# Will this change to a Trainium2 kernel pass its check?

The kernel runs 3 model parts in a row (whispe, codegen350, persimmon) on the 8 cores of one Trainium2 chip. It is written with Tile and Bass and kept as a source tree under src/, which a build step joins into one file. The check builds it, runs it in the instruction-level simulator with the race detector on, and compares the outputs with a reference. The source before the change passes.

## The change

~~~diff
--- a/src/codegen350/mlp.py
+++ b/src/codegen350/mlp.py
@@ -1,5 +1,5 @@
 from src.common.arena import Banks
-from src.common.env import ACT, BF16, F32, P, RANKS
+from src.common.env import ACT, ALU, BF16, F32, P, RANKS
 from src.common.hot import Hot, hidden_jobs
 from src.common.mlp import Partial, hidden, total
 from src.codegen350 import config as C
@@ -26,13 +26,10 @@
         st, x = self.st, self.env.exchange
         yield from self.sum.add([(st.w_o[:, 0, :], st.mix[:, _cols(self.b)])], False, True)
         x.scatter(x.inbox.parts[self.b][:], self.part[:].rearrange("p s f -> p (s f)"))
-def finish(env, st, y0, b, bank):
-    own = slice(b * C.BLOCK, (b + 1) * C.BLOCK)
+def finish(env, st, b, bank):
     ps = env.arena.bank(bank, [P, C.KT, C.BLOCK], F32, "c_sum")
-    total(env, ps[:], env.exchange.inbox.parts[b][:].rearrange("p r (k i) -> p r k i", i=C.BLOCK), env.consts.ident, [y0[:, :, own]])
-    for ct in range(C.KT):
-        env.bias.onto_features("c.b_down", ps[:, ct, :], ct, True)
-    env.nc.vector.tensor_copy(st.y1[:, :, own], ps[:])
+    total(env, ps[:], env.exchange.inbox.parts[b][:].rearrange("p r (k i) -> p r k i", i=C.BLOCK), env.consts.ident)
+    env.nc.vector.tensor_tensor(st.y1[:, :, b * C.BLOCK : (b + 1) * C.BLOCK], ps[:], st.resid[:, b, :, :], op=ALU.add)
 def rows_out(env, st, bank):
     nc, y1 = env.nc, env.exchange.inbox.y1
     ps = env.arena.bank(bank, [C.OWN, C.DIM], BF16, "c_rows")
--- a/src/codegen350/norm_in.py
+++ b/src/codegen350/norm_in.py
@@ -1,4 +1,4 @@
-from src.common.env import F32, P
+from src.common.env import ALU, F32, P
 from src.common.norms import norm_columns
 from src.codegen350 import config as C
 def norm_in(env, st, pool, y0, b, bank):
@@ -6,4 +6,6 @@
     sums = env.arena.bank(bank, [P, 2, C.BLOCK], F32, "c_ln")
     send = lambda _: env.exchange.gather(box.h[b][:].rearrange("p r k i -> p r (k i)"), st.h_own[:, b, :, :].rearrange("p k i -> p (k i)"))
     yield from norm_columns(env, pool, sums, {0: st.h_own[:, b, :, :]}, x, x, C.EPS, send)
+    bias = st.cols.col("b_down").unsqueeze(2).broadcast_to([P, C.KT, C.BLOCK])
+    env.nc.gpsimd.tensor_tensor(st.resid[:, b, :, :], x, bias, op=ALU.add)
 
--- a/src/codegen350/setup.py
+++ b/src/codegen350/setup.py
@@ -10,8 +10,7 @@
     st = State()
     w = lambda n: env.ins["codegen350_" + n]
     sec = env.stream.section("codegen_small")
-    st.rows, st.spans = load_rows(const, sec, {k: w(k) for k in ("g_a", "b_a", "b_up")}, "c", None)
-    env.bias.add_load(sec, "c.b_down", w("b_down"), None)
+    st.rows, st.spans = load_rows(const, sec, {k: w(k) for k in ("g_a", "b_a", "b_up", "b_down")}, "c", None)
     st.tables = {}
     for n in ("cos", "sin"):
         st.tables[n] = const.tile([P, C.TT, C.ROTATED // 2], BF16, name=f"{n}_rows")
@@ -61,6 +60,7 @@
 def place(env, st):
     a = env.arena
     st.h_own = a.place("c.h_own", [P, C.BLOCKS, C.KT, C.BLOCK], BF16)
+    st.resid = a.place("c.resid", [P, C.BLOCKS, C.KT, C.BLOCK], F32)
     st.k, st.mix = (a.place(f"c.{n}", [P, C.TOKENS], BF16) for n in ("k", "mix"))
     st.q = place_queries(env, "c", C.TOKENS)
     st.v = a.place("c.v", [P, C.TT, P], BF16)
--- a/src/common/arena.py
+++ b/src/common/arena.py
@@ -16,8 +16,8 @@
 _P_ACT = _row(_W1["w.w_o"][0], ("p.hid", 4096), ("p.xn_own", 512), ("p.twice", 1024))
 _IN = _row(_end(_W3), ("in.mix0", 1024), ("in.mix1", 512), *[(f"in.h{b}", 4096) for b in BLOCKS], *[(f"in.parts{b}", 4096) for b in BLOCKS], ("in.cols", 1024))
 _FRONT = _row(_end(_IN), *[(f"w.x{t}", 2048) for t in range(6)], ("w.q0", 1536), ("w.q1", 1536), ("w.k", 1536), ("w.v", 1536), ("w.h", 12288))
-_SOFT = _row(_end(_IN), *[(f"w.p{i}", 1536) for i in BLOCKS], *[(f"w.pt{i}", 1536) for i in BLOCKS])
-_C_ACT = _row(_end(_IN), ("c.h_own", 1024), ("c.q0", 1024), ("c.q1", 1024), ("c.k", 1024), ("c.v", 1024), ("c.mix", 1024), ("c.hid", 4096),
+_SOFT = _row(_end(_IN), *[(f"w.p{i}", 1536) for i in range(4)], *[(f"w.pt{i}", 1536) for i in BLOCKS])
+_C_ACT = _row(_end(_IN), ("c.h_own", 1024), ("c.resid", 2048), ("c.q0", 1024), ("c.q1", 1024), ("c.k", 1024), ("c.v", 1024), ("c.mix", 1024), ("c.hid", 4096),
               *[(f"c.p{i}", 1024) for i in range(2)], *[(f"c.pt{i}", 1024) for i in range(2)], ("c.y1", 1024))
 _TABLES = _row(_FRONT["w.h"][0], ("c.wide", 2048))
 _PART = _row(_FRONT["w.h"][0], ("part0", 4096), ("part1", 4096), ("w.rows", 2048), ("c.rows", 2048))
--- a/src/common/mlp.py
+++ b/src/common/mlp.py
@@ -34,8 +34,7 @@
             nc.scalar.copy(dst, src)
         else:
             nc.vector.tensor_copy(dst, src)
-def total(env, ps, parts, ident, more=(), start=True):
-    terms = [parts[:, r, :] for r in range(8)] + list(more)
-    for n, term in enumerate(terms):
-        env.nc.tensor.matmul(ps, ident[:], term, start=start and n == 0, stop=False, skip_group_check=True)
+def total(env, ps, parts, ident, start=True):
+    for r in range(8):
+        env.nc.tensor.matmul(ps, ident[:], parts[:, r], start=start and r == 0, stop=r == 7, skip_group_check=True)
 
--- a/src/common/softmax.py
+++ b/src/common/softmax.py
@@ -14,7 +14,7 @@
 class Pipeline:
     def __init__(self, env, pool, scores, turns, p, pt):
         self.env, self.pool = env, pool
-        self.scores, self.turns, self.p, self.pt = scores, turns, p, pt
+        self.scores, self.turns, self.p, self.pt, self.n = scores, turns, p, pt, 0
     def score(self, u):
         nc, c = self.env.nc, self.env.consts
         u.s = self.scores.take([P, u.keys], F32)
@@ -34,20 +34,24 @@
     def divide(self, u):
         nc = self.env.nc
         nc.vector.reciprocal(u.inv[:], u.total[:])
-        nc.vector.tensor_scalar(u.p[:], u.p[:], u.inv[:], None, op0=ALU.mult)
+        nc.gpsimd.tensor_scalar(u.p[:], u.p[:], u.inv[:], 1.0, op0=ALU.mult, op1=ALU.mult)
     def turn(self, u):
         nc = self.env.nc
         turned = self.turns.take([P, u.tiles, P], BF16)
         for rt in range(u.tiles):
             nc.tensor.transpose(turned[:, rt, :], u.p[:, rt * P : (rt + 1) * P], self.env.consts.ident[:])
         u.pt = self.pt.take([P, u.tiles, P], BF16)
-        nc.scalar.copy(u.pt[:], turned[:])
+        self.n += 1
+        if self.n % 2:
+            nc.scalar.copy(u.pt[:], turned[:])
+        else:
+            nc.vector.tensor_copy(u.pt[:], turned[:])
     def mix(self, u):
         for rt in range(u.tiles):
             self.env.nc.tensor.matmul(u.out()[u.e, :], u.v[:, rt, u.e], u.pt[:, rt, :], start=rt == 0, stop=rt == u.tiles - 1)
     def run(self, units, after, warm=None):
         n, late = len(units), []
-        for i in range(-2, n + 1):
+        for i in range(-2, n + 2):
             if i + 2 < n:
                 self.score(units[i + 2])
             if i < 1:
@@ -59,12 +63,12 @@
             for u in late:
                 after(u)
             late = []
-            if 0 <= i < n:
-                self.turn(units[i])
-            if 0 <= i - 1:
-                self.mix(units[i - 1])
-                late = [units[i - 1]]
-            if late and (late[0].urgent or i == n):
+            if 0 <= i - 1 < n:
+                self.turn(units[i - 1])
+            if 0 <= i - 2:
+                self.mix(units[i - 2])
+                late = [units[i - 2]]
+            if late and (late[0].urgent or i == n + 1):
                 after(late.pop())
             if i > 0:
                 self._warm(warm, i)
--- a/src/schedule.py
+++ b/src/schedule.py
@@ -71,14 +71,15 @@
     return att
 def whispe_attention(env, const, pool, w, c, p, att):
     fold = w_setup.fold(env, w, const)
-    play((att, 2), fold)
-    for _ in range(8):
+    play((att, 3))
+    for _ in range(4):
         play(att, fold)
+    play((att, 5))
     c_setup.widen(env, c)
     merge = w_merge.merge(env, w, pool, 0)
-    play(merge, (att, 2))
+    play(merge, (att, 2), (fold, 3))
     env.consts.warm(env, 8, 5)
-    drain(merge, att, fold)
+    drain(fold, merge, att)
     c_setup.turn(env, c, const)
     p_setup.turn(env, p, const)
     env.consts.table(env, ACT.Gelu_apprx_tanh)
@@ -123,7 +124,7 @@
     drain(queries)
     play((att, 3), add, att, add)
     drain(att)
-    c_mlp.finish(env, c, w.y0, 1, 2)
+    c_mlp.finish(env, c, 1, 2)
     p_setup.place(env, p)
     y1 = c.y1[:, :, 32:64]
     norm = p_norm.norm_in(env, p, pool, y1, 3)
@@ -143,7 +144,7 @@
     p_finish.take_residual(env, p)
     for half in range(2):
         p_mlp.down(env, p, 0, half)
-    c_mlp.finish(env, c, w.y0, 0, 6)
+    c_mlp.finish(env, c, 0, 6)
     c_mlp.rows_out(env, c, 7)
     finish = [p_finish.Finish(env, p, tt, 2 + tt) for tt in range(2)]
     p_mlp.down(env, p, 1, 0)
--- a/src/whispe/attention.py
+++ b/src/whispe/attention.py
@@ -4,7 +4,7 @@
 from src.whispe import config as C
 def attention(env, st, pool, order):
     a, nc, box = env.arena, env.nc, env.exchange.inbox
-    rings = (Ring(a, [f"w.{n}{i}" for i in range(3)]) for n in ("p", "pt"))
+    rings = (Ring(a, [f"w.{n}{i}" for i in range(k)]) for n, k in (("p", 4), ("pt", 3)))
     pipe = Pipeline(env, pool, Banks(a, (0, 2), "w_s"), Banks(a, (4,), "w_t"), *rings)
     units, banks, left = [], {}, [4, 2]
     for qt in order:
@@ -23,5 +23,5 @@
         left[g] -= 1
         if not left[g]:
             env.exchange.scatter(box.mix[g][:], st.mix[g][:].rearrange("p s i -> p (s i)"))
-    return pipe.run(units, after, {-1: 3, 0: 5, **{i: 1 for i in range(1, 12)}})
+    return pipe.run(units, after, {-1: 3, 0: 5, **{i: 1 for i in range(1, 13)}})
 
--- a/src/whispe/merge.py
+++ b/src/whispe/merge.py
@@ -1,4 +1,4 @@
-from src.common.env import ACT, BF16, F32, P
+from src.common.env import ACT, ALU, BF16, F32, P
 from src.common.norms import norm_columns
 from src.whispe import config as C
 def merge(env, st, pool, g):
@@ -23,5 +23,7 @@
     def sent(f):
         b = blocks[f]
         env.exchange.gather(box.h[b][:].rearrange("p r k i -> p r (k i)"), st.h2_own[b][:].rearrange("p k i -> p (k i)"))
+    bias = st.cols.col("b_down").unsqueeze(2).broadcast_to([P, C.KT, last - first])
     yield from norm_columns(env, pool, sums, outs, st.x1[:, :, own], near[:], C.EPS, sent, ACT.Gelu_apprx_tanh if g else ACT.Exp)
+    nc.gpsimd.tensor_tensor(st.x1[:, :, own], st.x1[:, :, own], bias, op=ALU.add)
 
--- a/src/whispe/mlp.py
+++ b/src/whispe/mlp.py
@@ -21,8 +21,6 @@
     own = slice(b * C.BLOCK, (b + 1) * C.BLOCK)
     ps = env.arena.bank(bank, [P, C.KT, C.BLOCK], F32, "w_sum")
     total(env, ps[:], env.exchange.inbox.parts[b][:].rearrange("p r (k i) -> p r k i", i=C.BLOCK), env.consts.ident)
-    for ct in range(C.KT):
-        env.bias.onto_features("w.b_down", ps[:, ct, :], ct, True)
     env.nc.vector.tensor_tensor(st.y0[:, :, own], ps[:], st.x1[:, :, own], op=ALU.add)
 def rows_out(env, st, bank):
     nc, y0 = env.nc, env.exchange.inbox.y0
--- a/src/whispe/norm_in.py
+++ b/src/whispe/norm_in.py
@@ -17,10 +17,11 @@
         nc.gpsimd.tensor_scalar(self.shift[:, one], self.mv[:, tt, 0:1], self.rstd[:, one], -1.0, op0=ALU.mult, op1=ALU.mult)
     def normalize(self, tt):
         nc, one, x = self.env.nc, slice(tt, tt + 1), self.st.x[tt]
-        if tt % 2:
-            nc.gpsimd.tensor_scalar(x[:], x[:], self.rstd[:, one], self.shift[:, one], op0=ALU.mult, op1=ALU.add)
+        if tt in (0, 2):
+            nc.scalar.activation(x[:], x[:], ACT.Identity, bias=self.shift[:, one], scale=self.rstd[:, one])
         else:
-            nc.scalar.activation(x[:], x[:], ACT.Identity, bias=self.shift[:, one], scale=self.rstd[:, one])
+            engine = nc.gpsimd if tt in (1, 3) else nc.vector
+            engine.tensor_scalar(x[:], x[:], self.rstd[:, one], self.shift[:, one], op0=ALU.mult, op1=ALU.add)
     def turn(self, third, warm=0):
         env, nc = self.env, self.env.nc
         self.turned = [self.banks.take([P, C.KT // 2, C.SPAN], BF16) for _ in range(2)]
@@ -33,5 +34,5 @@
         st = self.st
         for kt in range(C.KT):
             affine_columns(self.env, st.h[:, kt, third * C.SPAN : (third + 1) * C.SPAN], self.turned[kt % 2][:, kt // 2, :],
-                           st.gain[:, kt : kt + 1], st.bias[:, kt : kt + 1], "act" if kt % 2 else "dve")
+                           st.gain[:, kt : kt + 1], st.bias[:, kt : kt + 1], "act" if (kt % 4 == 3 if third == 2 else kt % 2) else "dve")
 
--- a/src/whispe/setup.py
+++ b/src/whispe/setup.py
@@ -21,9 +21,8 @@
         t = a.place(f"w.{n}", [P, C.KT, P], BF16)
         sec.add(t, t[:], w(n).rearrange("(p t) n -> p t n", t=C.KT))
         setattr(st, n, t)
-    st.rows, st.spans = load_rows(const, sec, {k: w(k) for k in ("b_q", "b_k", "b_v", "g_m", "b_m", "b_up")}, "w", nc.scalar)
-    for n in ("b_o", "b_down"):
-        env.bias.add_load(sec, f"w.{n}", w(n), None)
+    st.rows, st.spans = load_rows(const, sec, {k: w(k) for k in ("b_q", "b_k", "b_v", "g_m", "b_m", "b_up", "b_down")}, "w", nc.scalar)
+    env.bias.add_load(sec, "w.b_o", w("b_o"), None)
     st.own = a.place("w.own", [C.OWN, C.DIM], BF16)
     own = [bass.ds(env.rank * C.BLOCK + b * C.BLOCK * RANKS, C.BLOCK) for b in range(C.BLOCKS)]
     sec.group(st.own, [(st.own[b * C.BLOCK : (b + 1) * C.BLOCK, :], w("x")[own[b], :]) for b in range(C.BLOCKS)])
@@ -49,7 +48,7 @@
     st.b_up = const.tile([P, C.HT], F32, name="w_b_up")
     env.nc.vector.tensor_tensor(st.b_up[:], ps[:], st.cols.col("b_up"), op=ALU.add)
     yield
-    yield from fold_gain(env, st.w_up, st.cols.col("g_m"), "pool")
+    yield from fold_gain(env, st.w_up, st.cols.col("g_m"))
 def turn_gains(env, st, const):
     st.gain, st.bias = (const.tile([P, C.KT], F32, name=f"w_{n}_a32") for n in ("g", "b"))
     env.nc.vector.tensor_copy(st.gain[:], st.g_a[:])
~~~

## Review

The change adds c.resid to the row _C_ACT and a fourth w.p slot to _SOFT, both in src/common/arena.py. Which byte offsets do these rows get, and which other places share those bytes?

~~~text
$ cat -n src/common/arena.py | sed -n '1,80p'
1	from concourse import mybir
2	BANK, FLOAT32 = 2048, mybir.dt.float32
3	BLOCKS = range(3)
4	def _row(base, *items):
5	    out = {}
6	    for name, size in items:
7	        out[name] = (base, size)
8	        base += size
9	    return out
10	def _end(row):
11	    return max(a + n for a, n in row.values())
12	_W1 = _row(0, ("w.w_k", 2048), ("w.w_q", 2048), ("w.w_v", 2048), ("w.w_o", 16384), ("w.w_up", 8192), ("w.w_down", 8192))
13	_W2 = _row(_end(_W1), ("c.w_kqv", 6144), ("c.w_o", 2048), ("c.w_up", 8192), ("c.w_down", 8192))
14	_W3 = _row(_end(_W2), ("p.w_up", 32768), ("p.w_down", 32768))
15	_HID = _row(0, *[(f"w.hid{b}", 2048) for b in BLOCKS])
16	_P_ACT = _row(_W1["w.w_o"][0], ("p.hid", 4096), ("p.xn_own", 512), ("p.twice", 1024))
17	_IN = _row(_end(_W3), ("in.mix0", 1024), ("in.mix1", 512), *[(f"in.h{b}", 4096) for b in BLOCKS], *[(f"in.parts{b}", 4096) for b in BLOCKS], ("in.cols", 1024))
18	_FRONT = _row(_end(_IN), *[(f"w.x{t}", 2048) for t in range(6)], ("w.q0", 1536), ("w.q1", 1536), ("w.k", 1536), ("w.v", 1536), ("w.h", 12288))
19	_SOFT = _row(_end(_IN), *[(f"w.p{i}", 1536) for i in BLOCKS], *[(f"w.pt{i}", 1536) for i in BLOCKS])
20	_C_ACT = _row(_end(_IN), ("c.h_own", 1024), ("c.q0", 1024), ("c.q1", 1024), ("c.k", 1024), ("c.v", 1024), ("c.mix", 1024), ("c.hid", 4096),
21	              *[(f"c.p{i}", 1024) for i in range(2)], *[(f"c.pt{i}", 1024) for i in range(2)], ("c.y1", 1024))
22	_TABLES = _row(_FRONT["w.h"][0], ("c.wide", 2048))
23	_PART = _row(_FRONT["w.h"][0], ("part0", 4096), ("part1", 4096), ("w.rows", 2048), ("c.rows", 2048))
24	_P_PART = _row(_PART["part0"][0], ("part00", 2048), ("part01", 2048), ("part10", 2048), ("part11", 2048))
25	_BACK = _row(_end(_FRONT), ("w.mix0", 1024), ("w.mix1", 512), ("w.x1", 3072), *[(f"w.h2_own{b}", 512) for b in BLOCKS], ("w.y0", 1536), ("w.own", 2048))
26	_P_BACK = _row(_end(_FRONT), ("p.x_flat", 1024), ("p.y2", 1024), ("p.pos0", 1024), ("p.pos1", 1024))
27	PLAN = {**_W1, **_W2, **_W3, **_HID, **_P_ACT, **_IN, **_FRONT, **_SOFT, **_C_ACT, **_TABLES, **_PART, **_P_PART, **_BACK, **_P_BACK}
28	class Arena:
29	    def __init__(self, env, stack):
30	        self.sbuf = stack.enter_context(env.tc.tile_pool(name="arena", bufs=1))
31	        self.psum = stack.enter_context(env.tc.psum_pool(name="banks", bufs=1))
32	    def place(self, name, shape, dtype):
33	        at, size = PLAN[name]
34	        n = {"bfloat16": 2, "float32": 4}[dtype.name]
35	        for d in shape[1:]:
36	            n *= d
37	        assert n <= size, (name, n, size)
38	        return self.sbuf.tile(list(shape), dtype, name=name.replace(".", "_"), offset=at)
39	    def bank(self, first, shape, dtype, name):
40	        return self.psum.tile(list(shape), dtype, name=name, tag=f"bank{first}_{name}", offset=first * BANK)
41	class Banks:
42	    def __init__(self, arena, firsts, name):
43	        self.arena, self.firsts, self.name, self.n = arena, firsts, name, 0
44	    def next(self):
45	        return self.firsts[self.n % len(self.firsts)]
46	    def take(self, shape, dtype):
47	        first = self.next()
48	        self.n += 1
49	        return self.arena.bank(first, shape, dtype, self.name)
50	class Ring:
51	    def __init__(self, arena, names):
52	        self.arena, self.names, self.n = arena, names, 0
53	    def take(self, shape, dtype):
54	        self.n += 1
55	        return self.arena.place(self.names[(self.n - 1) % len(self.names)], shape, dtype)
~~~

From the common end of _IN, _SOFT now covers 4*1536 + 3*1536 = 10752 bytes, inside the 6*2048 = 12288 bytes of the w.x slots. c.resid starts at 1024, c.p0 moves to 12288 (w.q0) and c.y1 to 16384, across w.k and w.v. Part slots start at 18432, beyond c.y1 (17408). In which order does src/schedule.py place and use these tiles?

~~~text
$ cat -n src/schedule.py | sed -n '28,107p'
28	        env.consts.warm(env, 26)
29	        att = whispe_front(env, const, pool, w)
30	        w_setup.place_hidden(env, w)
31	        whispe_attention(env, const, pool, w, c, p, att)
32	        whispe_mlp(env, const, pool, w, c, p)
33	        down = codegen(env, const, pool, w, c, p)
34	        persimmon(env, w, c, p, down)
35	def part(env, n):
36	    return env.arena.place(f"part{n % 2}", [P, RANKS, 256], BF16)
37	def whispe_front(env, const, pool, w):
38	    norm, project, warm = w_norm.NormIn(env, w, pool), w_qkv.Project(env, w), env.consts.warm
39	    w_setup.turn_gains(env, w, const)
40	    norm.moments(0)
41	    norm.normalize(0)
42	    norm.moments(1)
43	    norm.normalize(1)
44	    for tt in (2, 3, 4):
45	        norm.moments(tt)
46	    norm.turn(0, 2)
47	    warm(env, 2)
48	    norm.affine(0)
49	    w_setup.turn(env, w, const)
50	    norm.normalize(2)
51	    norm.normalize(3)
52	    norm.moments(5)
53	    project.turned("k", 0)
54	    project.turned("q", 0)
55	    project.values(0)
56	    norm.turn(1, 2)
57	    norm.affine(1)
58	    norm.normalize(4)
59	    norm.normalize(5)
60	    project.turned("k", 1)
61	    project.turned("q", 1)
62	    project.values(1)
63	    norm.turn(2, 2)
64	    warm(env, 3)
65	    norm.affine(2)
66	    project.turned("k", 2)
67	    att = w_attention.attention(env, w, pool, (2, 3, 0, 1, 4, 5))
68	    play(att)
69	    project.values(2)
70	    project.turned("q", 2)
71	    return att
72	def whispe_attention(env, const, pool, w, c, p, att):
73	    fold = w_setup.fold(env, w, const)
74	    play((att, 2), fold)
75	    for _ in range(8):
76	        play(att, fold)
77	    c_setup.widen(env, c)
78	    merge = w_merge.merge(env, w, pool, 0)
79	    play(merge, (att, 2))
80	    env.consts.warm(env, 8, 5)
81	    drain(merge, att, fold)
82	    c_setup.turn(env, c, const)
83	    p_setup.turn(env, p, const)
84	    env.consts.table(env, ACT.Gelu_apprx_tanh)
85	    env.consts.warm(env, 3, 5)
86	def whispe_mlp(env, const, pool, w, c, p):
87	    p_setup.load(env, p, "w_up", env.consts.probe(env, env.exchange.inbox.h[1][:, 0, 0, :]))
88	    w_mlp.up_hot(env, w, 1)
89	    fold = c_setup.fold(env, c, const)
90	    for _ in w_mlp.up(env, w, 0):
91	        play((fold, 3))
92	    merge = w_merge.merge(env, w, pool, 1)
93	    play(merge)
94	    for b in (1, 0):
95	        for _ in w_mlp.down(env, w, b, part(env, 1 - b)):
96	            play((fold, 2), merge)
97	    drain(merge, fold)
98	    c_setup.place(env, c)
99	    up, p_fold = w_mlp.up(env, w, 2), p_setup.fold(env, p, const)
100	    play((p_fold, 2), (up, 4))
101	    w_mlp.finish(env, w, 1, 6)
102	    norm = {b: c_norm.norm_in(env, c, pool, w.y0, b, (4, 7)[b]) for b in (1, 0)}
103	    play((p_fold, 1), norm[1], (p_fold, 2), norm[1], p_fold)
104	    drain(norm[1])
105	    w_mlp.finish(env, w, 0, 5)
106	    play(norm[0], p_fold, norm[0], p_fold)
107	    drain(norm[0], p_fold, w_mlp.down(env, w, 2, part(env, 0)))
~~~

The diff makes b_down a row of load_rows, folds st.w_up without "pool", and reads st.cols in the merge. Where does src/whispe/setup.py create st.cols?

~~~text
$ cat -n src/whispe/setup.py | sed -n '1,75p'
1	from concourse import bass
2	from src.common.env import ALU, BF16, F32, P, RANKS
3	from src.common.fold import fold_bias, fold_gain
4	from src.common.softmax import place_queries
5	from src.common.vectors import load_rows, turn_rows
6	from src.whispe import config as C
7	class State:
8	    pass
9	def load(env, const):
10	    nc, a = env.nc, env.arena
11	    st = State()
12	    w = lambda n: env.ins["whispe_" + n]
13	    sec = env.stream.section("whispe")
14	    st.x = [a.place(f"w.x{tt}", [P, C.DIM], BF16) for tt in range(C.TT)]
15	    for tt in range(C.TT):
16	        sec.add(st.x[tt], st.x[tt][:], w("x")[tt * P : (tt + 1) * P, :])
17	    st.g_a, st.b_a = (const.tile([P, C.KT], BF16, name=f"w_{n}") for n in ("g_a", "b_a"))
18	    for n in ("g_a", "b_a"):
19	        sec.add(getattr(st, n), getattr(st, n)[:], w(n).rearrange("(p t) -> p t", t=C.KT), nc.scalar)
20	    for n in ("w_k", "w_q", "w_v"):
21	        t = a.place(f"w.{n}", [P, C.KT, P], BF16)
22	        sec.add(t, t[:], w(n).rearrange("(p t) n -> p t n", t=C.KT))
23	        setattr(st, n, t)
24	    st.rows, st.spans = load_rows(const, sec, {k: w(k) for k in ("b_q", "b_k", "b_v", "g_m", "b_m", "b_up")}, "w", nc.scalar)
25	    for n in ("b_o", "b_down"):
26	        env.bias.add_load(sec, f"w.{n}", w(n), None)
27	    st.own = a.place("w.own", [C.OWN, C.DIM], BF16)
28	    own = [bass.ds(env.rank * C.BLOCK + b * C.BLOCK * RANKS, C.BLOCK) for b in range(C.BLOCKS)]
29	    sec.group(st.own, [(st.own[b * C.BLOCK : (b + 1) * C.BLOCK, :], w("x")[own[b], :]) for b in range(C.BLOCKS)])
30	    for n, pieces in (("w_up", 2), ("w_o", 4), ("w_down", 2)):
31	        setattr(st, n, sec.weight(f"w.{n}", w(n), pieces))
32	    sec.issue()
33	    return st
34	def place(env, st):
35	    a, blocks = env.arena, range(C.BLOCKS)
36	    st.h = a.place("w.h", [P, C.KT, C.TOKENS], BF16)
37	    st.k = a.place("w.k", [P, C.TOKENS], BF16)
38	    st.q = place_queries(env, "w", C.TOKENS)
39	    st.v = a.place("w.v", [P, C.TT, P], BF16)
40	    st.mix = [a.place(f"w.mix{g}", [P, RANKS, b - a0], BF16) for g, (a0, b) in enumerate(C.GROUPS)]
41	    st.x1 = a.place("w.x1", [P, C.KT, C.OWN], F32)
42	    st.h2_own = [a.place(f"w.h2_own{b}", [P, C.KT, C.BLOCK], BF16) for b in blocks]
43	    st.y0 = a.place("w.y0", [P, C.KT, C.OWN], BF16)
44	def place_hidden(env, st):
45	    st.hid = [env.arena.place(f"w.hid{b}", [P, C.HT, C.SPAN], BF16) for b in range(C.BLOCKS)]
46	def fold(env, st, const):
47	    ps = env.arena.bank(7, [P, C.HT], F32, "fold")
48	    yield from fold_bias(env, ps, st.w_up, st.cols.exact("b_m"))
49	    st.b_up = const.tile([P, C.HT], F32, name="w_b_up")
50	    env.nc.vector.tensor_tensor(st.b_up[:], ps[:], st.cols.col("b_up"), op=ALU.add)
51	    yield
52	    yield from fold_gain(env, st.w_up, st.cols.col("g_m"), "pool")
53	def turn_gains(env, st, const):
54	    st.gain, st.bias = (const.tile([P, C.KT], F32, name=f"w_{n}_a32") for n in ("g", "b"))
55	    env.nc.vector.tensor_copy(st.gain[:], st.g_a[:])
56	    env.nc.vector.tensor_copy(st.bias[:], st.b_a[:])
57	def turn(env, st, const):
58	    st.cols = turn_rows(env, const, env.arena.bank(7, [P, 128], BF16, "cols"), st.rows, st.spans, "w")
59	    st.b_q = const.tile([P, 1], F32, name="w_b_q")
60	    env.nc.vector.tensor_scalar(st.b_q[:], st.cols.col("b_q"), C.SCALE, None, op0=ALU.mult)
~~~

src/schedule.py lines 74 to 81 step fold against att and merge, and the whispe fold takes bank 7 before its first yield, the columns coming from turn at line 49. c place comes at line 98, after both attention and merge. Where are fold_bias, fold_gain, turn_rows, load_rows, play and drain defined?

~~~text
$ grep -rnE 'fold_bias|fold_gain|turn_rows|load_rows|def (play|drain|exact|col|onto_features|add_load)\b|total\(|"b_down"|b_down|bank\(' src
src/common/arena.py:39:    def bank(self, first, shape, dtype, name):
src/common/arena.py:49:        return self.arena.bank(first, shape, dtype, self.name)
src/common/hot.py:5:        self.banks = [env.arena.bank(b, [P, 512], F32, f"hot_{name}") for b in banks]
src/common/mlp.py:37:def total(env, ps, parts, ident, more=(), start=True):
src/common/order.py:1:def play(*line):
src/common/order.py:9:def drain(*stages):
src/common/consts.py:20:        ps = env.arena.bank(bank, [P, 512], F32, "warm") if n else None
src/common/consts.py:26:        ps = env.arena.bank(bank, [P, ap.shape[1]], F32, "probe")
src/common/vectors.py:5:    def col(self, name, t=None):
src/common/vectors.py:8:    def exact(self, name):
src/common/vectors.py:11:def load_rows(pool, section, vectors, name, queue):
src/common/vectors.py:21:def turn_rows(env, pool, bank, rows, spans, name):
src/common/vectors.py:31:    def add_load(self, section, name, ap, queue):
src/common/vectors.py:34:    def onto_features(self, name, ps, t, stop):
src/common/fold.py:2:def fold_bias(env, ps, w, bias):
src/common/fold.py:8:def fold_gain(env, w, gain, engine="dve"):
src/whispe/mlp.py:22:    ps = env.arena.bank(bank, [P, C.KT, C.BLOCK], F32, "w_sum")
src/whispe/mlp.py:23:    total(env, ps[:], env.exchange.inbox.parts[b][:].rearrange("p r (k i) -> p r k i", i=C.BLOCK), env.consts.ident)
src/whispe/mlp.py:25:        env.bias.onto_features("w.b_down", ps[:, ct, :], ct, True)
src/whispe/mlp.py:29:    ps = env.arena.bank(bank, [C.OWN, C.DIM], BF16, "w_rows")
src/whispe/setup.py:3:from src.common.fold import fold_bias, fold_gain
src/whispe/setup.py:5:from src.common.vectors import load_rows, turn_rows
src/whispe/setup.py:24:    st.rows, st.spans = load_rows(const, sec, {k: w(k) for k in ("b_q", "b_k", "b_v", "g_m", "b_m", "b_up")}, "w", nc.scalar)
src/whispe/setup.py:25:    for n in ("b_o", "b_down"):
src/whispe/setup.py:47:    ps = env.arena.bank(7, [P, C.HT], F32, "fold")
src/whispe/setup.py:48:    yield from fold_bias(env, ps, st.w_up, st.cols.exact("b_m"))
src/whispe/setup.py:52:    yield from fold_gain(env, st.w_up, st.cols.col("g_m"), "pool")
src/whispe/setup.py:58:    st.cols = turn_rows(env, const, env.arena.bank(7, [P, 128], BF16, "cols"), st.rows, st.spans, "w")
src/whispe/merge.py:8:    y = env.arena.bank(7, [P, C.KT, last - first], F32, "w_y")
src/whispe/merge.py:20:    sums = env.arena.bank(5, [P, 2, last - first], F32, "w_ln")
src/whispe/attention.py:15:            banks[qt] = a.bank(6, [P, P], F32, "w_m")
src/persimmon/config.py:12:    "persimmon_w_up": (None, ALL), "persimmon_b_up": (ALL,), "persimmon_w_down": (ALL, None), "persimmon_b_down": (ALL,),
src/persimmon/norm_in.py:5:    sums = env.arena.bank(bank, [P, 2, C.BLOCK], F32, "p_ln")
src/persimmon/setup.py:2:from src.common.fold import add_high, fold_bias, scale_high
src/persimmon/setup.py:3:from src.common.vectors import load_rows, turn_rows
src/persimmon/setup.py:11:    st.rows, st.spans = load_rows(const, sec, {k: w(k) for k in ("g_m", "b_m", "b_up")}, "p", None)
src/persimmon/setup.py:12:    env.bias.add_load(sec, "p.b_down", w("b_down"), None)
src/persimmon/setup.py:20:    st.cols = turn_rows(env, const, env.arena.bank(3, [P, 128], BF16, "cols"), st.rows, st.spans, "p")
src/persimmon/setup.py:22:    ps = env.arena.bank(3, [P, C.HT], F32, "fold")
src/persimmon/setup.py:23:    yield from fold_bias(env, ps, st.w_up, st.cols.exact("b_m"))
(62 lines in all)
~~~

The drain and play order of fold, att and merge changes in the diff. Which banks and tiles does the merge in src/whispe/merge.py take, and what lies between its yields?

~~~text
$ cat -n src/whispe/merge.py | sed -n '1,30p'
1	from src.common.env import ACT, BF16, F32, P
2	from src.common.norms import norm_columns
3	from src.whispe import config as C
4	def merge(env, st, pool, g):
5	    nc, box = env.nc, env.exchange.inbox
6	    first, last = C.GROUPS[g]
7	    own = slice(first, last)
8	    y = env.arena.bank(7, [P, C.KT, last - first], F32, "w_y")
9	    for ct in range(C.KT):
10	        nc.tensor.matmul(y[:, ct, :], st.own[:, ct * P : (ct + 1) * P], env.consts.ident[: C.OWN, own], start=ct == 0, stop=False, skip_group_check=True)
11	    for ct in range(C.KT):
12	        env.bias.onto_features("w.b_o", y[:, ct, :], ct, False)
13	    yield
14	    for ct in range(C.KT):
15	        for r in range(C.KT):
16	            nc.tensor.matmul(y[:, ct, :], st.w_o[:, r, ct * P : (ct + 1) * P], box.mix[g][:, r, :], start=False, stop=r == C.KT - 1, skip_group_check=True)
17	    near = pool.tile([P, C.KT, last - first], BF16, name="x1_near", bufs=1)
18	    nc.vector.tensor_copy(near[:], y[:])
19	    nc.scalar.copy(st.x1[:, :, own], y[:])
20	    sums = env.arena.bank(5, [P, 2, last - first], F32, "w_ln")
21	    blocks = {f - first: f // C.BLOCK for f in range(first, last, C.BLOCK)}
22	    outs = {f: st.h2_own[b][:] for f, b in reversed(blocks.items())}
23	    def sent(f):
24	        b = blocks[f]
25	        env.exchange.gather(box.h[b][:].rearrange("p r k i -> p r (k i)"), st.h2_own[b][:].rearrange("p k i -> p (k i)"))
26	    yield from norm_columns(env, pool, sums, outs, st.x1[:, :, own], near[:], C.EPS, sent, ACT.Gelu_apprx_tanh if g else ACT.Exp)
~~~

Merge and c norm_in add a bias after the norm_columns generator named in the diff. What does norm_columns in src/common/norms.py yield, read and write, and on which engines?

~~~text
$ cat -n src/common/norms.py | sed -n '1,75p'
1	from src.common.env import ACT, ALU, BF16, F32, P
2	CHUNK = 512
3	def row_moments(env, pool, mv, x):
4	    nc = env.nc
5	    rows, cols = x.shape
6	    n = cols // CHUNK
7	    stats = pool.tile([rows, n, nc.vector.BN_STATS_DIM], F32, name="ln_stats")
8	    for c in range(n):
9	        nc.vector.bn_stats(stats[:, c, :], x[:, c * CHUNK : (c + 1) * CHUNK])
10	    nc.vector.bn_aggr(mv, stats[:])
11	def affine_columns(env, out, turned, gain, bias, engine):
12	    if engine == "act":
13	        env.nc.scalar.activation(out, turned, ACT.Identity, bias=bias, scale=gain)
14	    else:
15	        env.nc.vector.tensor_scalar(out, turned, gain, bias, op0=ALU.mult, op1=ALU.add)
16	def norm_columns(env, pool, sums, outs, x, x_bf16, eps, sent, then=ACT.Gelu_apprx_tanh):
17	    nc = env.nc
18	    _, tiles, n = x.shape
19	    dim = tiles * P
20	    wide = [P, tiles, n]
21	    env.consts.table(env, ACT.Sqrt)
22	    for t in range(tiles):
23	        nc.tensor.matmul(sums[:, 0, :], env.consts.ones[:], x_bf16[:, t, :], start=t == 0, stop=t == tiles - 1)
24	    yield
25	    c = pool.tile(wide, F32, name="lc_c", bufs=1)
26	    nc.vector.scalar_tensor_tensor(c[:], sums[:, 0, :].unsqueeze(1).broadcast_to(wide), -1.0 / dim, x, op0=ALU.mult, op1=ALU.add)
27	    sq = pool.tile(wide, BF16, name="lc_sq", bufs=1)
28	    nc.vector.tensor_tensor(sq[:], c[:], c[:], op=ALU.mult)
29	    for t in range(tiles):
30	        nc.tensor.matmul(sums[:, 1, :], env.consts.ones[:], sq[:, t, :], start=t == 0, stop=t == tiles - 1)
31	    yield
32	    std, scale = (pool.tile([P, n], F32, name=f"lc_{k}", bufs=1) for k in ("std", "scale"))
33	    nc.scalar.activation(std[:], sums[:, 1, :], ACT.Sqrt, bias=eps_tile(env, pool, eps), scale=1.0 / dim)
34	    env.consts.table(env, then)
35	    nc.vector.reciprocal(scale[:], std[:])
36	    for first, out in outs.items():
37	        part = slice(first, first + out.shape[2])
38	        nc.vector.tensor_tensor(out, c[:, :, part], scale[:, part].unsqueeze(1).broadcast_to(list(out.shape)), op=ALU.mult)
39	        sent(first)
40	def eps_tile(env, pool, eps):
41	    if not hasattr(env.consts, "eps"):
42	        env.consts.eps = {}
43	    if eps not in env.consts.eps:
44	        tile = env.consts.pool.tile([P, 1], F32, name="eps")
45	        env.nc.gpsimd.memset(tile[:], eps)
46	        env.consts.eps[eps] = tile
47	    return env.consts.eps[eps][:]
~~~

The softmax Pipeline run loop is deepened by one stage in the diff. Where do its yields, reads of the rings and warm calls stand in src/common/softmax.py?

~~~text
$ cat -n src/common/softmax.py | sed -n '1,80p'
1	from src.common.env import ACT, ALU, AXIS, BF16, F32, P
2	CHUNK = 512
3	def place_queries(env, layer, tokens):
4	    out = []
5	    for h in range(2):
6	        out.append(env.arena.place(f"{layer}.q{h}", [P, tokens], BF16))
7	        env.nc.gpsimd.memset(out[h][(1 - h) * P // 2 : (2 - h) * P // 2, :], 0.0)
8	    return out
9	class Unit:
10	    def __init__(self, q, k, v, head, head_dim, qt, keys, causal, out, urgent=False):
11	        self.q, self.k, self.v, self.qt, self.keys, self.causal, self.out, self.urgent = q, k, v, qt, keys, causal, out, urgent
12	        self.e = slice(head * head_dim, (head + 1) * head_dim)
13	        self.tiles = keys // P
14	class Pipeline:
15	    def __init__(self, env, pool, scores, turns, p, pt):
16	        self.env, self.pool = env, pool
17	        self.scores, self.turns, self.p, self.pt = scores, turns, p, pt
18	    def score(self, u):
19	        nc, c = self.env.nc, self.env.consts
20	        u.s = self.scores.take([P, u.keys], F32)
21	        for a in range(0, u.keys, CHUNK):
22	            z = min(u.keys, a + CHUNK)
23	            last = u.causal and z == u.keys
24	            nc.tensor.matmul(u.s[:, a:z], u.q[:, u.qt * P : (u.qt + 1) * P], u.k[:, a:z], start=True, stop=not last, skip_group_check=u.causal)
25	        if u.causal:
26	            nc.tensor.matmul(u.s[:, u.keys - P :], c.ident[:], c.mask[:], start=False, stop=True, skip_group_check=True)
27	    def exp(self, u):
28	        nc = self.env.nc
29	        low, total, inv = (self.pool.tile([P, 1], F32, name=f"sm_{n}", bufs=3) for n in ("low", "sum", "inv"))
30	        nc.vector.reduce_max(low[:], u.s[:], axis=AXIS.X, negate=True)
31	        u.p = self.p.take([P, u.keys], BF16)
32	        nc.scalar.activation(u.p[:], u.s[:], ACT.Exp, bias=low[:], accum_out=total[:])
33	        u.total, u.inv = total, inv
34	    def divide(self, u):
35	        nc = self.env.nc
36	        nc.vector.reciprocal(u.inv[:], u.total[:])
37	        nc.vector.tensor_scalar(u.p[:], u.p[:], u.inv[:], None, op0=ALU.mult)
38	    def turn(self, u):
39	        nc = self.env.nc
40	        turned = self.turns.take([P, u.tiles, P], BF16)
41	        for rt in range(u.tiles):
42	            nc.tensor.transpose(turned[:, rt, :], u.p[:, rt * P : (rt + 1) * P], self.env.consts.ident[:])
43	        u.pt = self.pt.take([P, u.tiles, P], BF16)
44	        nc.scalar.copy(u.pt[:], turned[:])
45	    def mix(self, u):
46	        for rt in range(u.tiles):
47	            self.env.nc.tensor.matmul(u.out()[u.e, :], u.v[:, rt, u.e], u.pt[:, rt, :], start=rt == 0, stop=rt == u.tiles - 1)
48	    def run(self, units, after, warm=None):
49	        n, late = len(units), []
50	        for i in range(-2, n + 1):
51	            if i + 2 < n:
52	                self.score(units[i + 2])
53	            if i < 1:
54	                self._warm(warm, i)
55	            if 0 <= i + 1 < n:
56	                self.exp(units[i + 1])
57	            if 0 <= i < n:
58	                self.divide(units[i])
59	            for u in late:
60	                after(u)
61	            late = []
62	            if 0 <= i < n:
63	                self.turn(units[i])
64	            if 0 <= i - 1:
65	                self.mix(units[i - 1])
66	                late = [units[i - 1]]
67	            if late and (late[0].urgent or i == n):
68	                after(late.pop())
69	            if i > 0:
70	                self._warm(warm, i)
71	            yield i
72	    def _warm(self, warm, i):
73	        self.env.consts.warm(self.env, (warm or {}).get(i, 0), self.turns.next())
~~~

In the new run order exp(units[i + 1]) takes a p slot before turn(units[i - 1]) reads its own, so a ring of two p slots would be taken again before its read. PLAN holds c.p0 and c.p1 alone for codegen. Which pipelines are built in src/, and with which rings?

~~~text
$ grep -rnE 'Pipeline|Ring\(|pipe\.|softmax|Banks\(|range\(k\)|c\.p' src
src/main.py:6:from src.persimmon import config as persimmon_config
src/main.py:13:    env.rank = env.nc.partition_id()
src/schedule.py:11:from src.persimmon import finish as p_finish
src/schedule.py:12:from src.persimmon import mlp as p_mlp
src/schedule.py:13:from src.persimmon import norm_in as p_norm
src/schedule.py:14:from src.persimmon import setup as p_setup
src/common/arena.py:21:              *[(f"c.p{i}", 1024) for i in range(2)], *[(f"c.pt{i}", 1024) for i in range(2)], ("c.y1", 1024))
src/common/arena.py:31:        self.psum = stack.enter_context(env.tc.psum_pool(name="banks", bufs=1))
src/common/softmax.py:14:class Pipeline:
src/whispe/norm_in.py:9:        self.banks = Banks(env.arena, range(4), "turn")
src/whispe/mlp.py:9:    return hidden(env, Banks(env.arena, banks, "w_up"), st.w_up, lambda kt: env.exchange.inbox.h[b][:, :, kt, :], C.HT, gelu)
src/whispe/mlp.py:18:    yield from Partial(env, Banks(env.arena, banks, "w_dn"), part, C.KT, ("dve", "act")).add(terms, True, True)
src/whispe/setup.py:4:from src.common.softmax import place_queries
src/whispe/attention.py:3:from src.common.softmax import Pipeline, Unit
src/whispe/attention.py:7:    rings = (Ring(a, [f"w.{n}{i}" for i in range(3)]) for n in ("p", "pt"))
src/whispe/attention.py:8:    pipe = Pipeline(env, pool, Banks(a, (0, 2), "w_s"), Banks(a, (4,), "w_t"), *rings)
src/whispe/attention.py:26:    return pipe.run(units, after, {-1: 3, 0: 5, **{i: 1 for i in range(1, 12)}})
src/whispe/qkv.py:7:        self.banks = Banks(env.arena, (4, 5, 6, 7), "qkv")
src/persimmon/norm_in.py:3:from src.persimmon import config as C
src/persimmon/mlp.py:3:from src.persimmon import config as C
src/persimmon/setup.py:4:from src.persimmon import config as C
src/persimmon/finish.py:3:from src.persimmon import config as C
src/persimmon/finish.py:4:from src.persimmon.mlp import half_of
src/codegen350/mlp.py:11:    return hidden(env, Banks(env.arena, (0, 1), "c_up"), st.w_up, lambda kt: env.exchange.inbox.h[b][:, :, kt, :], C.HT, gelu)
src/codegen350/mlp.py:21:        self.sum = Partial(env, Banks(env.arena, (4, 5, 6, 7), "c_dn"), part, C.KT, ("dve", "act"))
src/codegen350/setup.py:4:from src.common.softmax import place_queries
src/codegen350/attention.py:3:from src.common.softmax import Pipeline, Unit
src/codegen350/attention.py:7:    rings = (Ring(a, [f"c.{n}{i}" for i in range(2)]) for n in ("p", "pt"))
src/codegen350/attention.py:8:    pipe = Pipeline(env, pool, Banks(a, (0, 1), "c_s"), Banks(a, (2,), "c_t"), *rings)
src/codegen350/attention.py:21:    return pipe.run(units, after, {-1: 2, 0: 2})
src/codegen350/qkv.py:7:        self.banks = Banks(env.arena, (0, 1), "c_qkv")
~~~

The arena places tiles through sbuf.tile and psum.tile with an explicit offset, lines 38 and 40 of src/common/arena.py. Where do the docs say what happens when such a placement overlaps a tile still to be read: release, wait, or overwrite?

~~~text
$ grep -rnE 'offset.*(overlap|release)|overlap|last (use|read|access)|released tile|[Dd]eadlock|use.after|stale' docs
(library or docs, not printed)
~~~

src/codegen350/attention.py line 7 gives codegen rings of two slots, which the diff leaves. The docs grep pointed to docs/trainium-docs/programming-models/02-tile.md, line 48: a first write waits for tiles written earlier at those bytes. What does that page say of a read of the older tile issued after that write?

~~~text
$ grep -rnE 'offset=|may overlap|earlier tile|old tile|older|released|stale|Deadlock detected' docs/trainium-docs/programming-models/02-tile.md
(library or docs, not printed)
~~~

The grep over src/ put the second Pipeline in src/codegen350/attention.py with rings of two. With how many keys each does it run its units, and in what order?

~~~text
$ cat -n src/codegen350/attention.py | sed -n '1,30p'
1	from src.common.arena import Banks, Ring
2	from src.common.env import F32, P
3	from src.common.softmax import Pipeline, Unit
4	from src.codegen350 import config as C
5	def attention(env, st, pool, blocks):
6	    a, nc = env.arena, env.nc
7	    rings = (Ring(a, [f"c.{n}{i}" for i in range(2)]) for n in ("p", "pt"))
8	    pipe = Pipeline(env, pool, Banks(a, (0, 1), "c_s"), Banks(a, (2,), "c_t"), *rings)
9	    units, banks = [], {}
10	    for b in blocks:
11	        for qt in (2 * b + 1, 2 * b):
12	            for h in range(C.HEADS_HERE):
13	                units.append(Unit(st.q[h], st.k, st.v, h, C.HEAD_DIM, qt, (qt + 1) * P, True, lambda qt=qt: mixed(qt), h == 1))
14	    def mixed(qt):
15	        if qt // 2 not in banks:
16	            banks[qt // 2] = a.bank(3, [P, 2, P], F32, "c_m")
17	        return banks[qt // 2][:, qt % 2, :]
18	    def after(u):
19	        if u.e.start:
20	            nc.vector.tensor_copy(st.mix[:, u.qt * P : (u.qt + 1) * P], u.out())
21	    return pipe.run(units, after, {-1: 2, 0: 2})
~~~

Codegen's exp waits for the older slot's last use per page line 48; turn(i-1) follows only score(i+2) on the tensor engine. Fold and merge both take bank 7, and fold now has 4 steps before the merge, formerly 9. src/common/fold.py is listed by the grep over fold_bias: how many yields stand before the bank's last reader?

~~~text
$ cat -n src/common/fold.py | sed -n '1,24p'
1	from src.common.env import ALU, P
2	def fold_bias(env, ps, w, bias):
3	    k_tiles = w.shape[1]
4	    for t in range(w.shape[2] // P):
5	        for kt in range(k_tiles):
6	            env.nc.tensor.matmul(ps[:, t : t + 1], w[:, kt, t * P : (t + 1) * P], bias[:, kt : kt + 1], start=kt == 0, stop=kt == k_tiles - 1)
7	        yield
8	def fold_gain(env, w, gain, engine="dve"):
9	    for kt in range(w.shape[1]):
10	        if engine == "pool":
11	            env.nc.gpsimd.tensor_scalar(w[:, kt, :], w[:, kt, :], gain[:, kt : kt + 1], 1.0, op0=ALU.mult, op1=ALU.mult)
12	        else:
13	            env.nc.vector.tensor_scalar(w[:, kt, :], w[:, kt, :], gain[:, kt : kt + 1], None, op0=ALU.mult)
14	        yield
15	def scale_high(env, w, gain):
16	    half = w.shape[1] // 2
17	    for kt in range(half, 2 * half):
18	        env.nc.gpsimd.tensor_scalar(w[:, kt, :], w[:, kt, :], gain[:, kt : kt + 1], 1.0, op0=ALU.mult, op1=ALU.mult)
19	        yield
20	def add_high(env, w, gain):
21	    half = w.shape[1] // 2
22	    for kt in range(half):
23	        env.nc.vector.scalar_tensor_tensor(w[:, kt, :], w[:, kt, :], gain[:, kt : kt + 1], w[:, kt + half, :], op0=ALU.mult, op1=ALU.add)
24	        yield
~~~

In src/common/fold.py, fold_bias yields at line 7 once per column tile: w_up has 8192 / (8*2) = 512 columns, with KT 8 as 2048 / (128*2), so 512 / 128 = 4 yields. Four fold steps issue the matmuls but leave the vector read at src/whispe/setup.py line 50 for the fifth. Order inside play was not read. Does the changed kernel hang on bank 7?

## Verdict

1. The change cuts the fold steps ahead of merge(0) from 1 + 8 = 9 to 4 and deepens the softmax pipeline by one stage.
2. The fold accumulator and merge's y share bank 7 (src/whispe/setup.py line 47, src/whispe/merge.py line 8). fold_bias takes 4 steps; its vector reader, setup.py line 50, comes in the fifth. Formerly that lay before merge.
3. Now merge's first y matmul waits on the tensor engine for that reader, since an overlapping tile waits for the older tile's last use. The attention had 1+3+4+5 = 13 steps, i = -2 to 10, so i = 11 and 12 follow merge. At i = 12 turn(units[11]) is the twelfth turn, so the vector engine copies its transposes. The transposes stand behind y on the tensor engine, and the copy likely stands ahead of the fold reader on the vector engine, play likely running its arguments left to right. That closes a cycle.
4. Codegen's two p slots: exp(i+1) takes unit i-1's slot before turn(i-1). Only score(i+2) stands between on the tensor engine, and its bank is freed by exp(i), so this likely runs, though it stays open.
5. Arena: the 10752 bytes of _SOFT fit in w.x; c.y1 ends at 17408, below part0 at 18432; c is placed at schedule line 98, after the attention. No clash.
6. The whispe bias adds, moved into merge, follow the reads of x1 by norm_columns; x1 aliasing and rounding stay less weighty. The bank 7 cycle decides.

Forecast: deadlock.

## The check

~~~text
tile_stack_whispe_codegen350_persimmon.py: 33 modules, 1277 lines
E   concourse.bass_interp.DeadlockException: Deadlock detected!
E   Tile w_y_943 (needed by I-944, InstMatmult from src/whispe/merge.py:10) is waiting for a slot of tag 'bank7_w_y' of pool 'banks' (bufs=1); live tiles on the bytes of that tag's free slots: fold_668.
E   If tiles on the same bytes must be live at the same time, give one of them other bytes, for example with offset= or a larger ring window.
Core 0 deadlocked waiting for tile slot w_y_943 (space=PSUM, bytes=262144, tag=Some("bank7_w_y_banks_105")) in I-944
(cores stuck: [0]; every core's waits and its program are in check.log)
1 failed
~~~

## Finding the cause

The check hung at the build on bank 7: w_y_943 waits while fold_668 is live, as forecast. A fifth fold step before merge would issue the vector read. Left unread was the order inside play and drain, which src/schedule.py lines 79 to 82 depend on. Do src/common/order.py's play and drain step their arguments left to right?

~~~text
$ cat -n src/common/order.py | sed -n '1,20p'
1	def play(*line):
2	    for item in line:
3	        stage, n = item if isinstance(item, tuple) else (item, 1)
4	        for _ in range(n):
5	            if hasattr(stage, "__next__"):
6	                next(stage, None)
7	            else:
8	                stage()
9	def drain(*stages):
10	    for stage in stages:
11	        for _ in stage:
12	            pass
13	def chain(*stages):
14	    for stage in stages:
15	        if hasattr(stage, "__next__"):
16	            yield from stage
17	        else:
18	            made = stage()
19	            if hasattr(made, "__next__"):
20	                yield from made
~~~

The message gives one live tile, fold_668. Which lines step att, fold and merge there now, as the diff left them?

~~~text
$ grep -rnE 'play\(|drain\(|range\(|merge|fold' src/schedule.py
16:from src.whispe import merge as w_merge
68:    play(att)
73:    fold = w_setup.fold(env, w, const)
74:    play((att, 3))
75:    for _ in range(4):
76:        play(att, fold)
77:    play((att, 5))
79:    merge = w_merge.merge(env, w, pool, 0)
80:    play(merge, (att, 2), (fold, 3))
82:    drain(fold, merge, att)
90:    fold = c_setup.fold(env, c, const)
92:        play((fold, 3))
93:    merge = w_merge.merge(env, w, pool, 1)
94:    play(merge)
97:            play((fold, 2), merge)
98:    drain(merge, fold)
100:    up, p_fold = w_mlp.up(env, w, 2), p_setup.fold(env, p, const)
101:    play((p_fold, 2), (up, 4))
104:    play((p_fold, 1), norm[1], (p_fold, 2), norm[1], p_fold)
105:    drain(norm[1])
107:    play(norm[0], p_fold, norm[0], p_fold)
108:    drain(norm[0], p_fold, w_mlp.down(env, w, 2, part(env, 0)))
111:    drain(project.run(1))
115:    play(keys)
117:    drain(keys, p_setup.scale(env, p))
120:    drain(down[1].attention())
123:    play(queries, add)
124:    drain(queries)
125:    play((att, 3), add, att, add)
126:    drain(att)
131:    play(norm)
133:    play(norm)
135:    drain(norm)
137:    drain(c_mlp.up(env, c, 0), add)
143:    drain(down.mlp(), down.attention())
145:    for half in range(2):
149:    finish = [p_finish.Finish(env, p, tt, 2 + tt) for tt in range(2)]
151:    for half in range(2):
~~~

The message names one waiting tile, w_y_943. Does check.log name further waits or engine queues that bear on fold_668, line 50 of src/whispe/setup.py, or the attention's turns?

~~~text
$ grep -rnE 'fold_668|w_y_943|whispe/setup.py|w_t_|softmax.py|waiting' check.log
2:Core 0, ins I-945, InstMatmult from src/whispe/merge.py:10 deadlocked waiting for instruction I-944, InstMatmult from src/whispe/merge.py:10 to start in instruction I-945
3:Core 0, ins I-946, InstMatmult from src/whispe/merge.py:10 deadlocked waiting for instruction I-945, InstMatmult from src/whispe/merge.py:10 to start in instruction I-946
4:Core 0, ins I-946, InstMatmult from src/whispe/merge.py:10 deadlocked waiting for instruction I-944, InstMatmult from src/whispe/merge.py:10 to start in instruction I-946
5:Core 0, ins I-947, InstMatmult from src/whispe/merge.py:10 deadlocked waiting for instruction I-946, InstMatmult from src/whispe/merge.py:10 to start in instruction I-947
6:Core 0, ins I-947, InstMatmult from src/whispe/merge.py:10 deadlocked waiting for instruction I-944, InstMatmult from src/whispe/merge.py:10 to start in instruction I-947
7:Core 0, ins I-947, InstMatmult from src/whispe/merge.py:10 deadlocked waiting for instruction I-945, InstMatmult from src/whispe/merge.py:10 to start in instruction I-947
8:Core 0, ins I-948, InstMatmult from src/whispe/merge.py:10 deadlocked waiting for instruction I-945, InstMatmult from src/whispe/merge.py:10 to start in instruction I-948
9:Core 0, ins I-948, InstMatmult from src/whispe/merge.py:10 deadlocked waiting for instruction I-947, InstMatmult from src/whispe/merge.py:10 to start in instruction I-948
10:Core 0, ins I-948, InstMatmult from src/whispe/merge.py:10 deadlocked waiting for instruction I-944, InstMatmult from src/whispe/merge.py:10 to start in instruction I-948
11:Core 0, ins I-948, InstMatmult from src/whispe/merge.py:10 deadlocked waiting for instruction I-946, InstMatmult from src/whispe/merge.py:10 to start in instruction I-948
12:Core 0, ins I-949, InstMatmult from src/whispe/merge.py:10 deadlocked waiting for instruction I-945, InstMatmult from src/whispe/merge.py:10 to start in instruction I-949
13:Core 0, ins I-949, InstMatmult from src/whispe/merge.py:10 deadlocked waiting for instruction I-947, InstMatmult from src/whispe/merge.py:10 to start in instruction I-949
14:Core 0, ins I-949, InstMatmult from src/whispe/merge.py:10 deadlocked waiting for instruction I-944, InstMatmult from src/whispe/merge.py:10 to start in instruction I-949
15:Core 0, ins I-949, InstMatmult from src/whispe/merge.py:10 deadlocked waiting for instruction I-948, InstMatmult from src/whispe/merge.py:10 to start in instruction I-949
16:Core 0, ins I-949, InstMatmult from src/whispe/merge.py:10 deadlocked waiting for instruction I-946, InstMatmult from src/whispe/merge.py:10 to start in instruction I-949
17:Core 0, ins I-950, InstMatmult from src/whispe/merge.py:10 deadlocked waiting for instruction I-945, InstMatmult from src/whispe/merge.py:10 to start in instruction I-950
18:Core 0, ins I-950, InstMatmult from src/whispe/merge.py:10 deadlocked waiting for instruction I-949, InstMatmult from src/whispe/merge.py:10 to start in instruction I-950
[cut]
~~~

order.py confirms that play steps its arguments left to right and that drain empties them in turn; check.log's first lines name only I-944 onward, behind merge's first matmul. Lines 68 to 80 of src/schedule.py hold the counts. Does a fifth fold step ahead of merge, with the attention's 13 steps kept, clear bank 7 in time?

Merge's first matmul, I-944 at src/whispe/merge.py:10, waits for bank 7, where fold_668 is live. The fold takes four steps for its matmuls (src/common/fold.py lines 4 to 7), and the bank's reader, the vector add at src/whispe/setup.py:50, is issued in the fifth. The change cut the fold steps ahead of merge from nine to four (src/schedule.py:75). play runs left to right, so at line 80 both attention steps precede the fifth fold step. The second makes the twelfth turn, whose transposes queue behind I-944 on the tensor engine and whose vector copy queues ahead of the add on the vector engine. Neither engine can proceed.

~~~diff
--- a/src/schedule.py
+++ b/src/schedule.py
@@ -72,9 +72,9 @@
 def whispe_attention(env, const, pool, w, c, p, att):
     fold = w_setup.fold(env, w, const)
     play((att, 3))
-    for _ in range(4):
+    for _ in range(5):
         play(att, fold)
-    play((att, 5))
+    play((att, 4))
     c_setup.widen(env, c)
     merge = w_merge.merge(env, w, pool, 0)
     play(merge, (att, 2), (fold, 3))
~~~

The scheduler should give bank 7 to merge after the vector add, so the build gets past w_y_943, and the kernel likely passes. The attention still has 1 + 3 + 5 + 4 = 13 steps there. The open risk is codegen's two p slots under the deeper pipeline.

~~~text
tile_stack_whispe_codegen350_persimmon.py: 33 modules, 1277 lines
Relative error of output 0 in the simulator: 3.471e-03
Relative error of output 1 in the simulator: 5.095e-03
Relative error of output 2 in the simulator: 5.961e-03
1 passed
~~~

The fix was run again with one part left out at a time (lines of the changed kernel):
- src/schedule.py:75: needed; without it: E   concourse.bass_interp.DeadlockException: Deadlock detected!
- src/schedule.py:77: not needed, the check passes without it.

What is left of the fix, which passes:

~~~diff
--- a/src/schedule.py
+++ b/src/schedule.py
@@ -72,7 +72,7 @@
 def whispe_attention(env, const, pool, w, c, p, att):
     fold = w_setup.fold(env, w, const)
     play((att, 3))
-    for _ in range(4):
+    for _ in range(5):
         play(att, fold)
     play((att, 5))
     c_setup.widen(env, c)
~~~

## Why

The fold accumulator and merge's y both lie in bank 7 (src/whispe/setup.py:47, src/whispe/merge.py:8). Four fold steps issue the fold's matmuls; its reader, the vector add at setup.py:50, comes in the fifth. The change left four steps ahead of merge, and Tile's scheduler stopped at the build with w_y_943 waiting while fold_668 was live. By the source, merge's matmul holds back the attention's last transposes, and a vector copy of these precedes the add; the runs do not isolate that copy. With range(5) at src/schedule.py:75 the check passed, and leaving that line out brought the deadlock back. In these versions, nine or five fold steps ahead of merge issued the reader of bank 7 before merge's first matmul and passed, while four left it behind and deadlocked.

Read before the verdict: src/common/arena.py:1-80, src/schedule.py:28-107, src/whispe/setup.py:1-75, src/whispe/merge.py:1-30, src/common/norms.py:1-75, src/common/softmax.py:1-80, src/codegen350/attention.py:1-30, src/common/fold.py:1-24.
